# Will this change to a Trainium2 kernel pass its check?

The kernel runs 3 model parts in a row (whispe, codegen350, persimmon) on the 8 cores of one Trainium2 chip. It is written with Tile and Bass and kept as a source tree under src/, which a build step joins into one file. The check builds it, runs it in the instruction-level simulator with the race detector on, and compares the outputs with a reference. The source before the change passes.

## The change

~~~diff
--- a/src/codegen350/mlp.py
+++ b/src/codegen350/mlp.py
@@ -1,5 +1,5 @@
 from src.common.arena import Banks
-from src.common.env import ACT, BF16, F32, P, RANKS
+from src.common.env import ACT, ALU, BF16, F32, P, RANKS
 from src.common.hot import Hot, hidden_jobs
 from src.common.mlp import Partial, hidden, total
 from src.codegen350 import config as C
@@ -26,13 +26,10 @@
         st, x = self.st, self.env.exchange
         yield from self.sum.add([(st.w_o[:, 0, :], st.mix[:, _cols(self.b)])], False, True)
         x.scatter(x.inbox.parts[self.b][:], self.part[:].rearrange("p s f -> p (s f)"))
-def finish(env, st, y0, b, bank):
-    own = slice(b * C.BLOCK, (b + 1) * C.BLOCK)
+def finish(env, st, b, bank):
     ps = env.arena.bank(bank, [P, C.KT, C.BLOCK], F32, "c_sum")
-    total(env, ps[:], env.exchange.inbox.parts[b][:].rearrange("p r (k i) -> p r k i", i=C.BLOCK), env.consts.ident, [y0[:, :, own]])
-    for ct in range(C.KT):
-        env.bias.onto_features("c.b_down", ps[:, ct, :], ct, True)
-    env.nc.vector.tensor_copy(st.y1[:, :, own], ps[:])
+    total(env, ps[:], env.exchange.inbox.parts[b][:].rearrange("p r (k i) -> p r k i", i=C.BLOCK), env.consts.ident)
+    env.nc.vector.tensor_tensor(st.y1[:, :, b * C.BLOCK : (b + 1) * C.BLOCK], ps[:], st.resid[:, b, :, :], op=ALU.add)
 def rows_out(env, st, bank):
     nc, y1 = env.nc, env.exchange.inbox.y1
     ps = env.arena.bank(bank, [C.OWN, C.DIM], BF16, "c_rows")
--- a/src/codegen350/norm_in.py
+++ b/src/codegen350/norm_in.py
@@ -1,4 +1,4 @@
-from src.common.env import F32, P
+from src.common.env import ALU, F32, P
 from src.common.norms import norm_columns
 from src.codegen350 import config as C
 def norm_in(env, st, pool, y0, b, bank):
@@ -6,4 +6,6 @@
     sums = env.arena.bank(bank, [P, 2, C.BLOCK], F32, "c_ln")
     send = lambda _: env.exchange.gather(box.h[b][:].rearrange("p r k i -> p r (k i)"), st.h_own[:, b, :, :].rearrange("p k i -> p (k i)"))
     yield from norm_columns(env, pool, sums, {0: st.h_own[:, b, :, :]}, x, x, C.EPS, send)
+    bias = st.cols.col("b_down").unsqueeze(2).broadcast_to([P, C.KT, C.BLOCK])
+    env.nc.gpsimd.tensor_tensor(st.resid[:, b, :, :], x, bias, op=ALU.add)
 
--- a/src/codegen350/setup.py
+++ b/src/codegen350/setup.py
@@ -10,8 +10,7 @@
     st = State()
     w = lambda n: env.ins["codegen350_" + n]
     sec = env.stream.section("codegen_small")
-    st.rows, st.spans = load_rows(const, sec, {k: w(k) for k in ("g_a", "b_a", "b_up")}, "c", None)
-    env.bias.add_load(sec, "c.b_down", w("b_down"), None)
+    st.rows, st.spans = load_rows(const, sec, {k: w(k) for k in ("g_a", "b_a", "b_up", "b_down")}, "c", None)
     st.tables = {}
     for n in ("cos", "sin"):
         st.tables[n] = const.tile([P, C.TT, C.ROTATED // 2], BF16, name=f"{n}_rows")
@@ -61,6 +60,7 @@
 def place(env, st):
     a = env.arena
     st.h_own = a.place("c.h_own", [P, C.BLOCKS, C.KT, C.BLOCK], BF16)
+    st.resid = a.place("c.resid", [P, C.BLOCKS, C.KT, C.BLOCK], F32)
     st.k, st.mix = (a.place(f"c.{n}", [P, C.TOKENS], BF16) for n in ("k", "mix"))
     st.q = place_queries(env, "c", C.TOKENS)
     st.v = a.place("c.v", [P, C.TT, P], BF16)
--- a/src/common/arena.py
+++ b/src/common/arena.py
@@ -16,8 +16,8 @@
 _P_ACT = _row(_W1["w.w_o"][0], ("p.hid", 4096), ("p.xn_own", 512), ("p.twice", 1024))
 _IN = _row(_end(_W3), ("in.mix0", 1024), ("in.mix1", 512), *[(f"in.h{b}", 4096) for b in BLOCKS], *[(f"in.parts{b}", 4096) for b in BLOCKS], ("in.cols", 1024))
 _FRONT = _row(_end(_IN), *[(f"w.x{t}", 2048) for t in range(6)], ("w.q0", 1536), ("w.q1", 1536), ("w.k", 1536), ("w.v", 1536), ("w.h", 12288))
-_SOFT = _row(_end(_IN), *[(f"w.p{i}", 1536) for i in BLOCKS], *[(f"w.pt{i}", 1536) for i in BLOCKS])
-_C_ACT = _row(_end(_IN), ("c.h_own", 1024), ("c.q0", 1024), ("c.q1", 1024), ("c.k", 1024), ("c.v", 1024), ("c.mix", 1024), ("c.hid", 4096),
+_SOFT = _row(_end(_IN), *[(f"w.p{i}", 1536) for i in range(4)], *[(f"w.pt{i}", 1536) for i in BLOCKS])
+_C_ACT = _row(_end(_IN), ("c.h_own", 1024), ("c.resid", 2048), ("c.q0", 1024), ("c.q1", 1024), ("c.k", 1024), ("c.v", 1024), ("c.mix", 1024), ("c.hid", 4096),
               *[(f"c.p{i}", 1024) for i in range(2)], *[(f"c.pt{i}", 1024) for i in range(2)], ("c.y1", 1024))
 _TABLES = _row(_FRONT["w.h"][0], ("c.wide", 2048))
 _PART = _row(_FRONT["w.h"][0], ("part0", 4096), ("part1", 4096), ("w.rows", 2048), ("c.rows", 2048))
--- a/src/common/mlp.py
+++ b/src/common/mlp.py
@@ -34,8 +34,7 @@
             nc.scalar.copy(dst, src)
         else:
             nc.vector.tensor_copy(dst, src)
-def total(env, ps, parts, ident, more=(), start=True):
-    terms = [parts[:, r, :] for r in range(8)] + list(more)
-    for n, term in enumerate(terms):
-        env.nc.tensor.matmul(ps, ident[:], term, start=start and n == 0, stop=False, skip_group_check=True)
+def total(env, ps, parts, ident, start=True):
+    for r in range(8):
+        env.nc.tensor.matmul(ps, ident[:], parts[:, r], start=start and r == 0, stop=r == 7, skip_group_check=True)
 
--- a/src/common/softmax.py
+++ b/src/common/softmax.py
@@ -14,7 +14,7 @@
 class Pipeline:
     def __init__(self, env, pool, scores, turns, p, pt):
         self.env, self.pool = env, pool
-        self.scores, self.turns, self.p, self.pt = scores, turns, p, pt
+        self.scores, self.turns, self.p, self.pt, self.n = scores, turns, p, pt, 0
     def score(self, u):
         nc, c = self.env.nc, self.env.consts
         u.s = self.scores.take([P, u.keys], F32)
@@ -34,20 +34,24 @@
     def divide(self, u):
         nc = self.env.nc
         nc.vector.reciprocal(u.inv[:], u.total[:])
-        nc.vector.tensor_scalar(u.p[:], u.p[:], u.inv[:], None, op0=ALU.mult)
+        nc.gpsimd.tensor_scalar(u.p[:], u.p[:], u.inv[:], 1.0, op0=ALU.mult, op1=ALU.mult)
     def turn(self, u):
         nc = self.env.nc
         turned = self.turns.take([P, u.tiles, P], BF16)
         for rt in range(u.tiles):
             nc.tensor.transpose(turned[:, rt, :], u.p[:, rt * P : (rt + 1) * P], self.env.consts.ident[:])
         u.pt = self.pt.take([P, u.tiles, P], BF16)
-        nc.scalar.copy(u.pt[:], turned[:])
+        self.n += 1
+        if self.n % 2:
+            nc.scalar.copy(u.pt[:], turned[:])
+        else:
+            nc.vector.tensor_copy(u.pt[:], turned[:])
     def mix(self, u):
         for rt in range(u.tiles):
             self.env.nc.tensor.matmul(u.out()[u.e, :], u.v[:, rt, u.e], u.pt[:, rt, :], start=rt == 0, stop=rt == u.tiles - 1)
     def run(self, units, after, warm=None):
         n, late = len(units), []
-        for i in range(-2, n + 1):
+        for i in range(-2, n + 2):
             if i + 2 < n:
                 self.score(units[i + 2])
             if i < 1:
@@ -59,12 +63,12 @@
             for u in late:
                 after(u)
             late = []
-            if 0 <= i < n:
-                self.turn(units[i])
-            if 0 <= i - 1:
-                self.mix(units[i - 1])
-                late = [units[i - 1]]
-            if late and (late[0].urgent or i == n):
+            if 0 <= i - 1 < n:
+                self.turn(units[i - 1])
+            if 0 <= i - 2:
+                self.mix(units[i - 2])
+                late = [units[i - 2]]
+            if late and (late[0].urgent or i == n + 1):
                 after(late.pop())
             if i > 0:
                 self._warm(warm, i)
--- a/src/schedule.py
+++ b/src/schedule.py
@@ -71,14 +71,15 @@
     return att
 def whispe_attention(env, const, pool, w, c, p, att):
     fold = w_setup.fold(env, w, const)
-    play((att, 2), fold)
-    for _ in range(8):
+    play((att, 3))
+    for _ in range(4):
         play(att, fold)
+    play((att, 5))
     c_setup.widen(env, c)
     merge = w_merge.merge(env, w, pool, 0)
-    play(merge, (att, 2))
+    play(merge, (att, 2), (fold, 3))
     env.consts.warm(env, 8, 5)
-    drain(merge, att, fold)
+    drain(fold, merge, att)
     c_setup.turn(env, c, const)
     p_setup.turn(env, p, const)
     env.consts.table(env, ACT.Gelu_apprx_tanh)
@@ -123,7 +124,7 @@
     drain(queries)
     play((att, 3), add, att, add)
     drain(att)
-    c_mlp.finish(env, c, w.y0, 1, 2)
+    c_mlp.finish(env, c, 1, 2)
     p_setup.place(env, p)
     y1 = c.y1[:, :, 32:64]
     norm = p_norm.norm_in(env, p, pool, y1, 3)
@@ -143,7 +144,7 @@
     p_finish.take_residual(env, p)
     for half in range(2):
         p_mlp.down(env, p, 0, half)
-    c_mlp.finish(env, c, w.y0, 0, 6)
+    c_mlp.finish(env, c, 0, 6)
     c_mlp.rows_out(env, c, 7)
     finish = [p_finish.Finish(env, p, tt, 2 + tt) for tt in range(2)]
     p_mlp.down(env, p, 1, 0)
--- a/src/whispe/attention.py
+++ b/src/whispe/attention.py
@@ -4,7 +4,7 @@
 from src.whispe import config as C
 def attention(env, st, pool, order):
     a, nc, box = env.arena, env.nc, env.exchange.inbox
-    rings = (Ring(a, [f"w.{n}{i}" for i in range(3)]) for n in ("p", "pt"))
+    rings = (Ring(a, [f"w.{n}{i}" for i in range(k)]) for n, k in (("p", 4), ("pt", 3)))
     pipe = Pipeline(env, pool, Banks(a, (0, 2), "w_s"), Banks(a, (4,), "w_t"), *rings)
     units, banks, left = [], {}, [4, 2]
     for qt in order:
@@ -23,5 +23,5 @@
         left[g] -= 1
         if not left[g]:
             env.exchange.scatter(box.mix[g][:], st.mix[g][:].rearrange("p s i -> p (s i)"))
-    return pipe.run(units, after, {-1: 3, 0: 5, **{i: 1 for i in range(1, 12)}})
+    return pipe.run(units, after, {-1: 3, 0: 5, **{i: 1 for i in range(1, 13)}})
 
--- a/src/whispe/merge.py
+++ b/src/whispe/merge.py
@@ -1,4 +1,4 @@
-from src.common.env import ACT, BF16, F32, P
+from src.common.env import ACT, ALU, BF16, F32, P
 from src.common.norms import norm_columns
 from src.whispe import config as C
 def merge(env, st, pool, g):
@@ -23,5 +23,7 @@
     def sent(f):
         b = blocks[f]
         env.exchange.gather(box.h[b][:].rearrange("p r k i -> p r (k i)"), st.h2_own[b][:].rearrange("p k i -> p (k i)"))
+    bias = st.cols.col("b_down").unsqueeze(2).broadcast_to([P, C.KT, last - first])
     yield from norm_columns(env, pool, sums, outs, st.x1[:, :, own], near[:], C.EPS, sent, ACT.Gelu_apprx_tanh if g else ACT.Exp)
+    nc.gpsimd.tensor_tensor(st.x1[:, :, own], st.x1[:, :, own], bias, op=ALU.add)
 
--- a/src/whispe/mlp.py
+++ b/src/whispe/mlp.py
@@ -21,8 +21,6 @@
     own = slice(b * C.BLOCK, (b + 1) * C.BLOCK)
     ps = env.arena.bank(bank, [P, C.KT, C.BLOCK], F32, "w_sum")
     total(env, ps[:], env.exchange.inbox.parts[b][:].rearrange("p r (k i) -> p r k i", i=C.BLOCK), env.consts.ident)
-    for ct in range(C.KT):
-        env.bias.onto_features("w.b_down", ps[:, ct, :], ct, True)
     env.nc.vector.tensor_tensor(st.y0[:, :, own], ps[:], st.x1[:, :, own], op=ALU.add)
 def rows_out(env, st, bank):
     nc, y0 = env.nc, env.exchange.inbox.y0
--- a/src/whispe/norm_in.py
+++ b/src/whispe/norm_in.py
@@ -17,10 +17,11 @@
         nc.gpsimd.tensor_scalar(self.shift[:, one], self.mv[:, tt, 0:1], self.rstd[:, one], -1.0, op0=ALU.mult, op1=ALU.mult)
     def normalize(self, tt):
         nc, one, x = self.env.nc, slice(tt, tt + 1), self.st.x[tt]
-        if tt % 2:
-            nc.gpsimd.tensor_scalar(x[:], x[:], self.rstd[:, one], self.shift[:, one], op0=ALU.mult, op1=ALU.add)
+        if tt in (0, 2):
+            nc.scalar.activation(x[:], x[:], ACT.Identity, bias=self.shift[:, one], scale=self.rstd[:, one])
         else:
-            nc.scalar.activation(x[:], x[:], ACT.Identity, bias=self.shift[:, one], scale=self.rstd[:, one])
+            engine = nc.gpsimd if tt in (1, 3) else nc.vector
+            engine.tensor_scalar(x[:], x[:], self.rstd[:, one], self.shift[:, one], op0=ALU.mult, op1=ALU.add)
     def turn(self, third, warm=0):
         env, nc = self.env, self.env.nc
         self.turned = [self.banks.take([P, C.KT // 2, C.SPAN], BF16) for _ in range(2)]
@@ -33,5 +34,5 @@
         st = self.st
         for kt in range(C.KT):
             affine_columns(self.env, st.h[:, kt, third * C.SPAN : (third + 1) * C.SPAN], self.turned[kt % 2][:, kt // 2, :],
-                           st.gain[:, kt : kt + 1], st.bias[:, kt : kt + 1], "act" if kt % 2 else "dve")
+                           st.gain[:, kt : kt + 1], st.bias[:, kt : kt + 1], "act" if (kt % 4 == 3 if third == 2 else kt % 2) else "dve")
 
--- a/src/whispe/setup.py
+++ b/src/whispe/setup.py
@@ -21,9 +21,8 @@
         t = a.place(f"w.{n}", [P, C.KT, P], BF16)
         sec.add(t, t[:], w(n).rearrange("(p t) n -> p t n", t=C.KT))
         setattr(st, n, t)
-    st.rows, st.spans = load_rows(const, sec, {k: w(k) for k in ("b_q", "b_k", "b_v", "g_m", "b_m", "b_up")}, "w", nc.scalar)
-    for n in ("b_o", "b_down"):
-        env.bias.add_load(sec, f"w.{n}", w(n), None)
+    st.rows, st.spans = load_rows(const, sec, {k: w(k) for k in ("b_q", "b_k", "b_v", "g_m", "b_m", "b_up", "b_down")}, "w", nc.scalar)
+    env.bias.add_load(sec, "w.b_o", w("b_o"), None)
     st.own = a.place("w.own", [C.OWN, C.DIM], BF16)
     own = [bass.ds(env.rank * C.BLOCK + b * C.BLOCK * RANKS, C.BLOCK) for b in range(C.BLOCKS)]
     sec.group(st.own, [(st.own[b * C.BLOCK : (b + 1) * C.BLOCK, :], w("x")[own[b], :]) for b in range(C.BLOCKS)])
@@ -49,7 +48,7 @@
     st.b_up = const.tile([P, C.HT], F32, name="w_b_up")
     env.nc.vector.tensor_tensor(st.b_up[:], ps[:], st.cols.col("b_up"), op=ALU.add)
     yield
-    yield from fold_gain(env, st.w_up, st.cols.col("g_m"), "pool")
+    yield from fold_gain(env, st.w_up, st.cols.col("g_m"))
 def turn_gains(env, st, const):
     st.gain, st.bias = (const.tile([P, C.KT], F32, name=f"w_{n}_a32") for n in ("g", "b"))
     env.nc.vector.tensor_copy(st.gain[:], st.g_a[:])
~~~

## Review

The change adds a tile c.resid of 2048 bytes and a fourth w.p slot in src/common/arena.py, so the tiles behind them in the same two rows, _C_ACT and _SOFT, move. Which address rows exist, and which named tiles share bytes with the moved ones?

~~~text
$ cat -n src/common/arena.py | sed -n '1,80p'
1	from concourse import mybir
2	BANK, FLOAT32 = 2048, mybir.dt.float32
3	BLOCKS = range(3)
4	def _row(base, *items):
5	    out = {}
6	    for name, size in items:
7	        out[name] = (base, size)
8	        base += size
9	    return out
10	def _end(row):
11	    return max(a + n for a, n in row.values())
12	_W1 = _row(0, ("w.w_k", 2048), ("w.w_q", 2048), ("w.w_v", 2048), ("w.w_o", 16384), ("w.w_up", 8192), ("w.w_down", 8192))
13	_W2 = _row(_end(_W1), ("c.w_kqv", 6144), ("c.w_o", 2048), ("c.w_up", 8192), ("c.w_down", 8192))
14	_W3 = _row(_end(_W2), ("p.w_up", 32768), ("p.w_down", 32768))
15	_HID = _row(0, *[(f"w.hid{b}", 2048) for b in BLOCKS])
16	_P_ACT = _row(_W1["w.w_o"][0], ("p.hid", 4096), ("p.xn_own", 512), ("p.twice", 1024))
17	_IN = _row(_end(_W3), ("in.mix0", 1024), ("in.mix1", 512), *[(f"in.h{b}", 4096) for b in BLOCKS], *[(f"in.parts{b}", 4096) for b in BLOCKS], ("in.cols", 1024))
18	_FRONT = _row(_end(_IN), *[(f"w.x{t}", 2048) for t in range(6)], ("w.q0", 1536), ("w.q1", 1536), ("w.k", 1536), ("w.v", 1536), ("w.h", 12288))
19	_SOFT = _row(_end(_IN), *[(f"w.p{i}", 1536) for i in BLOCKS], *[(f"w.pt{i}", 1536) for i in BLOCKS])
20	_C_ACT = _row(_end(_IN), ("c.h_own", 1024), ("c.q0", 1024), ("c.q1", 1024), ("c.k", 1024), ("c.v", 1024), ("c.mix", 1024), ("c.hid", 4096),
21	              *[(f"c.p{i}", 1024) for i in range(2)], *[(f"c.pt{i}", 1024) for i in range(2)], ("c.y1", 1024))
22	_TABLES = _row(_FRONT["w.h"][0], ("c.wide", 2048))
23	_PART = _row(_FRONT["w.h"][0], ("part0", 4096), ("part1", 4096), ("w.rows", 2048), ("c.rows", 2048))
24	_P_PART = _row(_PART["part0"][0], ("part00", 2048), ("part01", 2048), ("part10", 2048), ("part11", 2048))
25	_BACK = _row(_end(_FRONT), ("w.mix0", 1024), ("w.mix1", 512), ("w.x1", 3072), *[(f"w.h2_own{b}", 512) for b in BLOCKS], ("w.y0", 1536), ("w.own", 2048))
26	_P_BACK = _row(_end(_FRONT), ("p.x_flat", 1024), ("p.y2", 1024), ("p.pos0", 1024), ("p.pos1", 1024))
27	PLAN = {**_W1, **_W2, **_W3, **_HID, **_P_ACT, **_IN, **_FRONT, **_SOFT, **_C_ACT, **_TABLES, **_PART, **_P_PART, **_BACK, **_P_BACK}
28	class Arena:
29	    def __init__(self, env, stack):
30	        self.sbuf = stack.enter_context(env.tc.tile_pool(name="arena", bufs=1))
31	        self.psum = stack.enter_context(env.tc.psum_pool(name="banks", bufs=1))
32	    def place(self, name, shape, dtype):
33	        at, size = PLAN[name]
34	        n = {"bfloat16": 2, "float32": 4}[dtype.name]
35	        for d in shape[1:]:
36	            n *= d
37	        assert n <= size, (name, n, size)
38	        return self.sbuf.tile(list(shape), dtype, name=name.replace(".", "_"), offset=at)
39	    def bank(self, first, shape, dtype, name):
40	        return self.psum.tile(list(shape), dtype, name=name, tag=f"bank{first}_{name}", offset=first * BANK)
41	class Banks:
42	    def __init__(self, arena, firsts, name):
43	        self.arena, self.firsts, self.name, self.n = arena, firsts, name, 0
44	    def next(self):
45	        return self.firsts[self.n % len(self.firsts)]
46	    def take(self, shape, dtype):
47	        first = self.next()
48	        self.n += 1
49	        return self.arena.bank(first, shape, dtype, self.name)
50	class Ring:
51	    def __init__(self, arena, names):
52	        self.arena, self.names, self.n = arena, names, 0
53	    def take(self, shape, dtype):
54	        self.n += 1
55	        return self.arena.place(self.names[(self.n - 1) % len(self.names)], shape, dtype)
~~~

Lines 17 to 26 give the rows: c.resid sits at 1024 after the end of _IN, c.y1 moves from 14336 to 16384 and so onto w.k and w.v, and w.pt2 now ends at 10752, inside w.x5. In what order does src/schedule.py place these tiles and play the generators?

~~~text
$ cat -n src/schedule.py | sed -n '1,80p'
1	from src.codegen350 import attention as c_attention
2	from src.codegen350 import mlp as c_mlp
3	from src.codegen350 import norm_in as c_norm
4	from src.codegen350 import qkv as c_qkv
5	from src.codegen350 import setup as c_setup
6	from src.common.env import ACT, BF16, P, RANKS
7	from src.common.exchange import Exchange
8	from src.common.order import chain, drain, play, weave
9	from src.common.stream import Stream
10	from src.common.vectors import BiasRows
11	from src.persimmon import finish as p_finish
12	from src.persimmon import mlp as p_mlp
13	from src.persimmon import norm_in as p_norm
14	from src.persimmon import setup as p_setup
15	from src.whispe import attention as w_attention
16	from src.whispe import merge as w_merge
17	from src.whispe import mlp as w_mlp
18	from src.whispe import norm_in as w_norm
19	from src.whispe import qkv as w_qkv
20	from src.whispe import setup as w_setup
21	def run(env, stack, const, pool):
22	    env.stream, env.bias = Stream(env), BiasRows(env, const, 1024)
23	    w, c, p = w_setup.load(env, const), c_setup.load_small(env, const), p_setup.load_small(env, const)
24	    c_setup.load(env, c)
25	    env.exchange = Exchange(env, stack, 28)
26	    w_setup.place(env, w)
27	    with env.tc.manual_schedule():
28	        env.consts.warm(env, 26)
29	        att = whispe_front(env, const, pool, w)
30	        w_setup.place_hidden(env, w)
31	        whispe_attention(env, const, pool, w, c, p, att)
32	        whispe_mlp(env, const, pool, w, c, p)
33	        down = codegen(env, const, pool, w, c, p)
34	        persimmon(env, w, c, p, down)
35	def part(env, n):
36	    return env.arena.place(f"part{n % 2}", [P, RANKS, 256], BF16)
37	def whispe_front(env, const, pool, w):
38	    norm, project, warm = w_norm.NormIn(env, w, pool), w_qkv.Project(env, w), env.consts.warm
39	    w_setup.turn_gains(env, w, const)
40	    norm.moments(0)
41	    norm.normalize(0)
42	    norm.moments(1)
43	    norm.normalize(1)
44	    for tt in (2, 3, 4):
45	        norm.moments(tt)
46	    norm.turn(0, 2)
47	    warm(env, 2)
48	    norm.affine(0)
49	    w_setup.turn(env, w, const)
50	    norm.normalize(2)
51	    norm.normalize(3)
52	    norm.moments(5)
53	    project.turned("k", 0)
54	    project.turned("q", 0)
55	    project.values(0)
56	    norm.turn(1, 2)
57	    norm.affine(1)
58	    norm.normalize(4)
59	    norm.normalize(5)
60	    project.turned("k", 1)
61	    project.turned("q", 1)
62	    project.values(1)
63	    norm.turn(2, 2)
64	    warm(env, 3)
65	    norm.affine(2)
66	    project.turned("k", 2)
67	    att = w_attention.attention(env, w, pool, (2, 3, 0, 1, 4, 5))
68	    play(att)
69	    project.values(2)
70	    project.turned("q", 2)
71	    return att
72	def whispe_attention(env, const, pool, w, c, p, att):
73	    fold = w_setup.fold(env, w, const)
74	    play((att, 2), fold)
75	    for _ in range(8):
76	        play(att, fold)
77	    c_setup.widen(env, c)
78	    merge = w_merge.merge(env, w, pool, 0)
79	    play(merge, (att, 2))
80	    env.consts.warm(env, 8, 5)
~~~

Open hazards: moved tiles on w.q, w.k, w.v and w.x5; order of att, fold and merge. How does src/whispe/setup.py fold and place?

~~~text
$ cat -n src/whispe/setup.py | sed -n '1,80p'
1	from concourse import bass
2	from src.common.env import ALU, BF16, F32, P, RANKS
3	from src.common.fold import fold_bias, fold_gain
4	from src.common.softmax import place_queries
5	from src.common.vectors import load_rows, turn_rows
6	from src.whispe import config as C
7	class State:
8	    pass
9	def load(env, const):
10	    nc, a = env.nc, env.arena
11	    st = State()
12	    w = lambda n: env.ins["whispe_" + n]
13	    sec = env.stream.section("whispe")
14	    st.x = [a.place(f"w.x{tt}", [P, C.DIM], BF16) for tt in range(C.TT)]
15	    for tt in range(C.TT):
16	        sec.add(st.x[tt], st.x[tt][:], w("x")[tt * P : (tt + 1) * P, :])
17	    st.g_a, st.b_a = (const.tile([P, C.KT], BF16, name=f"w_{n}") for n in ("g_a", "b_a"))
18	    for n in ("g_a", "b_a"):
19	        sec.add(getattr(st, n), getattr(st, n)[:], w(n).rearrange("(p t) -> p t", t=C.KT), nc.scalar)
20	    for n in ("w_k", "w_q", "w_v"):
21	        t = a.place(f"w.{n}", [P, C.KT, P], BF16)
22	        sec.add(t, t[:], w(n).rearrange("(p t) n -> p t n", t=C.KT))
23	        setattr(st, n, t)
24	    st.rows, st.spans = load_rows(const, sec, {k: w(k) for k in ("b_q", "b_k", "b_v", "g_m", "b_m", "b_up")}, "w", nc.scalar)
25	    for n in ("b_o", "b_down"):
26	        env.bias.add_load(sec, f"w.{n}", w(n), None)
27	    st.own = a.place("w.own", [C.OWN, C.DIM], BF16)
28	    own = [bass.ds(env.rank * C.BLOCK + b * C.BLOCK * RANKS, C.BLOCK) for b in range(C.BLOCKS)]
29	    sec.group(st.own, [(st.own[b * C.BLOCK : (b + 1) * C.BLOCK, :], w("x")[own[b], :]) for b in range(C.BLOCKS)])
30	    for n, pieces in (("w_up", 2), ("w_o", 4), ("w_down", 2)):
31	        setattr(st, n, sec.weight(f"w.{n}", w(n), pieces))
32	    sec.issue()
33	    return st
34	def place(env, st):
35	    a, blocks = env.arena, range(C.BLOCKS)
36	    st.h = a.place("w.h", [P, C.KT, C.TOKENS], BF16)
37	    st.k = a.place("w.k", [P, C.TOKENS], BF16)
38	    st.q = place_queries(env, "w", C.TOKENS)
39	    st.v = a.place("w.v", [P, C.TT, P], BF16)
40	    st.mix = [a.place(f"w.mix{g}", [P, RANKS, b - a0], BF16) for g, (a0, b) in enumerate(C.GROUPS)]
41	    st.x1 = a.place("w.x1", [P, C.KT, C.OWN], F32)
42	    st.h2_own = [a.place(f"w.h2_own{b}", [P, C.KT, C.BLOCK], BF16) for b in blocks]
43	    st.y0 = a.place("w.y0", [P, C.KT, C.OWN], BF16)
44	def place_hidden(env, st):
45	    st.hid = [env.arena.place(f"w.hid{b}", [P, C.HT, C.SPAN], BF16) for b in range(C.BLOCKS)]
46	def fold(env, st, const):
47	    ps = env.arena.bank(7, [P, C.HT], F32, "fold")
48	    yield from fold_bias(env, ps, st.w_up, st.cols.exact("b_m"))
49	    st.b_up = const.tile([P, C.HT], F32, name="w_b_up")
50	    env.nc.vector.tensor_tensor(st.b_up[:], ps[:], st.cols.col("b_up"), op=ALU.add)
51	    yield
52	    yield from fold_gain(env, st.w_up, st.cols.col("g_m"), "pool")
53	def turn_gains(env, st, const):
54	    st.gain, st.bias = (const.tile([P, C.KT], F32, name=f"w_{n}_a32") for n in ("g", "b"))
55	    env.nc.vector.tensor_copy(st.gain[:], st.g_a[:])
56	    env.nc.vector.tensor_copy(st.bias[:], st.b_a[:])
57	def turn(env, st, const):
58	    st.cols = turn_rows(env, const, env.arena.bank(7, [P, 128], BF16, "cols"), st.rows, st.spans, "w")
59	    st.b_q = const.tile([P, 1], F32, name="w_b_q")
60	    env.nc.vector.tensor_scalar(st.b_q[:], st.cols.col("b_q"), C.SCALE, None, op0=ALU.mult)
~~~

In src/common/softmax.py, at which step are the scores, the divide, the turn and the mix of one unit issued, and on which engines?

~~~text
$ cat -n src/common/softmax.py | sed -n '1,80p'
1	from src.common.env import ACT, ALU, AXIS, BF16, F32, P
2	CHUNK = 512
3	def place_queries(env, layer, tokens):
4	    out = []
5	    for h in range(2):
6	        out.append(env.arena.place(f"{layer}.q{h}", [P, tokens], BF16))
7	        env.nc.gpsimd.memset(out[h][(1 - h) * P // 2 : (2 - h) * P // 2, :], 0.0)
8	    return out
9	class Unit:
10	    def __init__(self, q, k, v, head, head_dim, qt, keys, causal, out, urgent=False):
11	        self.q, self.k, self.v, self.qt, self.keys, self.causal, self.out, self.urgent = q, k, v, qt, keys, causal, out, urgent
12	        self.e = slice(head * head_dim, (head + 1) * head_dim)
13	        self.tiles = keys // P
14	class Pipeline:
15	    def __init__(self, env, pool, scores, turns, p, pt):
16	        self.env, self.pool = env, pool
17	        self.scores, self.turns, self.p, self.pt = scores, turns, p, pt
18	    def score(self, u):
19	        nc, c = self.env.nc, self.env.consts
20	        u.s = self.scores.take([P, u.keys], F32)
21	        for a in range(0, u.keys, CHUNK):
22	            z = min(u.keys, a + CHUNK)
23	            last = u.causal and z == u.keys
24	            nc.tensor.matmul(u.s[:, a:z], u.q[:, u.qt * P : (u.qt + 1) * P], u.k[:, a:z], start=True, stop=not last, skip_group_check=u.causal)
25	        if u.causal:
26	            nc.tensor.matmul(u.s[:, u.keys - P :], c.ident[:], c.mask[:], start=False, stop=True, skip_group_check=True)
27	    def exp(self, u):
28	        nc = self.env.nc
29	        low, total, inv = (self.pool.tile([P, 1], F32, name=f"sm_{n}", bufs=3) for n in ("low", "sum", "inv"))
30	        nc.vector.reduce_max(low[:], u.s[:], axis=AXIS.X, negate=True)
31	        u.p = self.p.take([P, u.keys], BF16)
32	        nc.scalar.activation(u.p[:], u.s[:], ACT.Exp, bias=low[:], accum_out=total[:])
33	        u.total, u.inv = total, inv
34	    def divide(self, u):
35	        nc = self.env.nc
36	        nc.vector.reciprocal(u.inv[:], u.total[:])
37	        nc.vector.tensor_scalar(u.p[:], u.p[:], u.inv[:], None, op0=ALU.mult)
38	    def turn(self, u):
39	        nc = self.env.nc
40	        turned = self.turns.take([P, u.tiles, P], BF16)
41	        for rt in range(u.tiles):
42	            nc.tensor.transpose(turned[:, rt, :], u.p[:, rt * P : (rt + 1) * P], self.env.consts.ident[:])
43	        u.pt = self.pt.take([P, u.tiles, P], BF16)
44	        nc.scalar.copy(u.pt[:], turned[:])
45	    def mix(self, u):
46	        for rt in range(u.tiles):
47	            self.env.nc.tensor.matmul(u.out()[u.e, :], u.v[:, rt, u.e], u.pt[:, rt, :], start=rt == 0, stop=rt == u.tiles - 1)
48	    def run(self, units, after, warm=None):
49	        n, late = len(units), []
50	        for i in range(-2, n + 1):
51	            if i + 2 < n:
52	                self.score(units[i + 2])
53	            if i < 1:
54	                self._warm(warm, i)
55	            if 0 <= i + 1 < n:
56	                self.exp(units[i + 1])
57	            if 0 <= i < n:
58	                self.divide(units[i])
59	            for u in late:
60	                after(u)
61	            late = []
62	            if 0 <= i < n:
63	                self.turn(units[i])
64	            if 0 <= i - 1:
65	                self.mix(units[i - 1])
66	                late = [units[i - 1]]
67	            if late and (late[0].urgent or i == n):
68	                after(late.pop())
69	            if i > 0:
70	                self._warm(warm, i)
71	            yield i
72	    def _warm(self, warm, i):
73	        self.env.consts.warm(self.env, (warm or {}).get(i, 0), self.turns.next())
~~~

In src/whispe/attention.py, which units are built, in which order, and when does after() copy and scatter the mix?

~~~text
$ cat -n src/whispe/attention.py | sed -n '1,40p'
1	from src.common.arena import Banks, Ring
2	from src.common.env import ALU, F32, P
3	from src.common.softmax import Pipeline, Unit
4	from src.whispe import config as C
5	def attention(env, st, pool, order):
6	    a, nc, box = env.arena, env.nc, env.exchange.inbox
7	    rings = (Ring(a, [f"w.{n}{i}" for i in range(3)]) for n in ("p", "pt"))
8	    pipe = Pipeline(env, pool, Banks(a, (0, 2), "w_s"), Banks(a, (4,), "w_t"), *rings)
9	    units, banks, left = [], {}, [4, 2]
10	    for qt in order:
11	        for h in range(C.HEADS_HERE):
12	            units.append(Unit(st.q[h], st.k, st.v, h, C.HEAD_DIM, qt, C.TOKENS, False, lambda qt=qt: mixed(qt), h and qt in (order[3], order[-1])))
13	    def mixed(qt):
14	        if qt not in banks:
15	            banks[qt] = a.bank(6, [P, P], F32, "w_m")
16	        return banks[qt]
17	    def after(u):
18	        if u.e.start == 0:
19	            return
20	        g, b, first = u.qt // 4, u.qt // 2 % 2, u.qt % 2 * 4
21	        out, src = st.mix[g][:, first : first + 4, b * C.BLOCK : (b + 1) * C.BLOCK], mixed(u.qt)[:].rearrange("p (s i) -> p s i", s=4)
22	        nc.vector.tensor_scalar(out, src, st.cols.col("b_v"), None, op0=ALU.add)
23	        left[g] -= 1
24	        if not left[g]:
25	            env.exchange.scatter(box.mix[g][:], st.mix[g][:].rearrange("p s i -> p (s i)"))
26	    return pipe.run(units, after, {-1: 3, 0: 5, **{i: 1 for i in range(1, 12)}})
~~~

In src/whispe/merge.py, which bank, which tile and which blocks does each of the two merges touch before the new addition of b_down to x1?

~~~text
$ cat -n src/whispe/merge.py | sed -n '1,40p'
1	from src.common.env import ACT, BF16, F32, P
2	from src.common.norms import norm_columns
3	from src.whispe import config as C
4	def merge(env, st, pool, g):
5	    nc, box = env.nc, env.exchange.inbox
6	    first, last = C.GROUPS[g]
7	    own = slice(first, last)
8	    y = env.arena.bank(7, [P, C.KT, last - first], F32, "w_y")
9	    for ct in range(C.KT):
10	        nc.tensor.matmul(y[:, ct, :], st.own[:, ct * P : (ct + 1) * P], env.consts.ident[: C.OWN, own], start=ct == 0, stop=False, skip_group_check=True)
11	    for ct in range(C.KT):
12	        env.bias.onto_features("w.b_o", y[:, ct, :], ct, False)
13	    yield
14	    for ct in range(C.KT):
15	        for r in range(C.KT):
16	            nc.tensor.matmul(y[:, ct, :], st.w_o[:, r, ct * P : (ct + 1) * P], box.mix[g][:, r, :], start=False, stop=r == C.KT - 1, skip_group_check=True)
17	    near = pool.tile([P, C.KT, last - first], BF16, name="x1_near", bufs=1)
18	    nc.vector.tensor_copy(near[:], y[:])
19	    nc.scalar.copy(st.x1[:, :, own], y[:])
20	    sums = env.arena.bank(5, [P, 2, last - first], F32, "w_ln")
21	    blocks = {f - first: f // C.BLOCK for f in range(first, last, C.BLOCK)}
22	    outs = {f: st.h2_own[b][:] for f, b in reversed(blocks.items())}
23	    def sent(f):
24	        b = blocks[f]
25	        env.exchange.gather(box.h[b][:].rearrange("p r k i -> p r (k i)"), st.h2_own[b][:].rearrange("p k i -> p (k i)"))
26	    yield from norm_columns(env, pool, sums, outs, st.x1[:, :, own], near[:], C.EPS, sent, ACT.Gelu_apprx_tanh if g else ACT.Exp)
~~~

Pipeline.turn of unit i-1 now comes after exp of unit i+1, in the same step. With a p ring of two slots, exp of unit i+1 takes the slot of unit i-1 before that unit is turned. src/whispe/attention.py gets four slots; how many rings and units does src/codegen350/attention.py have?

~~~text
$ cat -n src/codegen350/attention.py | sed -n '1,50p'
1	from src.common.arena import Banks, Ring
2	from src.common.env import F32, P
3	from src.common.softmax import Pipeline, Unit
4	from src.codegen350 import config as C
5	def attention(env, st, pool, blocks):
6	    a, nc = env.arena, env.nc
7	    rings = (Ring(a, [f"c.{n}{i}" for i in range(2)]) for n in ("p", "pt"))
8	    pipe = Pipeline(env, pool, Banks(a, (0, 1), "c_s"), Banks(a, (2,), "c_t"), *rings)
9	    units, banks = [], {}
10	    for b in blocks:
11	        for qt in (2 * b + 1, 2 * b):
12	            for h in range(C.HEADS_HERE):
13	                units.append(Unit(st.q[h], st.k, st.v, h, C.HEAD_DIM, qt, (qt + 1) * P, True, lambda qt=qt: mixed(qt), h == 1))
14	    def mixed(qt):
15	        if qt // 2 not in banks:
16	            banks[qt // 2] = a.bank(3, [P, 2, P], F32, "c_m")
17	        return banks[qt // 2][:, qt % 2, :]
18	    def after(u):
19	        if u.e.start:
20	            nc.vector.tensor_copy(st.mix[:, u.qt * P : (u.qt + 1) * P], u.out())
21	    return pipe.run(units, after, {-1: 2, 0: 2})
~~~

Lines 7 and 11 to 13 of src/codegen350/attention.py show two slots c.p0 and c.p1 and, for one block, two values of qt with C.HEADS_HERE units each (four if that is 2), so exp of unit 2 takes the slot of unit 0 before turn of unit 0. What does docs/ say on tiles placed with an offset and on use after reuse?

~~~text
$ grep -rnE 'offset=|stale|reuse|recycl|released|manual_schedule|deadlock' docs
(library or docs, not printed)
~~~

The grep pointed to docs/trainium-docs/programming-models/02-tile.md lines 48 to 65 for tiles placed by hand. What happens when the older tile is accessed after the newer one is written?

~~~text
$ cat -n docs/trainium-docs/programming-models/02-tile.md | sed -n '20,68p'
(library or docs, not printed)
~~~

Line 48 says a first write waits for the last use of tiles written earlier on those bytes, and line 62 names a deadlock at the compile where a single instruction has one tile as input and, as output, a different tile that lies on the same bytes. So exp of unit 2 on scalar waits for turn of unit 0 on tensor. Does manual_schedule keep order per engine or over all engines, and what do lines 182 to 205 of docs/trainium-docs/programming-models/02-tile.md say on slots and on cycles?

~~~text
$ cat -n docs/trainium-docs/programming-models/02-tile.md | sed -n '182,206p'
(library or docs, not printed)
~~~

Rules, for a manual_schedule region, here without engines= (src/schedule.py line 27): the written order holds for each engine on its own, and the build ends in a deadlock where an instruction waits for a pool slot whose only release is written further down on its own engine. For c.p0 the two are on different engines: scalar needs it at exp(2), tensor frees it at turn(0). A second hazard: fold and merge both take bank 7, and fold now gets 4 plays before merge. How many yields precede its last use of the bank?

~~~text
$ cat -n src/common/fold.py | sed -n '1,40p'
1	from src.common.env import ALU, P
2	def fold_bias(env, ps, w, bias):
3	    k_tiles = w.shape[1]
4	    for t in range(w.shape[2] // P):
5	        for kt in range(k_tiles):
6	            env.nc.tensor.matmul(ps[:, t : t + 1], w[:, kt, t * P : (t + 1) * P], bias[:, kt : kt + 1], start=kt == 0, stop=kt == k_tiles - 1)
7	        yield
8	def fold_gain(env, w, gain, engine="dve"):
9	    for kt in range(w.shape[1]):
10	        if engine == "pool":
11	            env.nc.gpsimd.tensor_scalar(w[:, kt, :], w[:, kt, :], gain[:, kt : kt + 1], 1.0, op0=ALU.mult, op1=ALU.mult)
12	        else:
13	            env.nc.vector.tensor_scalar(w[:, kt, :], w[:, kt, :], gain[:, kt : kt + 1], None, op0=ALU.mult)
14	        yield
15	def scale_high(env, w, gain):
16	    half = w.shape[1] // 2
17	    for kt in range(half, 2 * half):
18	        env.nc.gpsimd.tensor_scalar(w[:, kt, :], w[:, kt, :], gain[:, kt : kt + 1], 1.0, op0=ALU.mult, op1=ALU.mult)
19	        yield
20	def add_high(env, w, gain):
21	    half = w.shape[1] // 2
22	    for kt in range(half):
23	        env.nc.vector.scalar_tensor_tensor(w[:, kt, :], w[:, kt, :], gain[:, kt : kt + 1], w[:, kt + half, :], op0=ALU.mult, op1=ALU.add)
24	        yield
~~~

Which values do the sizes KT, HT, OWN, BLOCK, BLOCKS, GROUPS and their like have, so that steps and tile bytes can be computed?

~~~text
$ grep -rnE '^ *[A-Z_, ]+ = ' src
src/common/arena.py:3:BLOCKS = range(3)
src/common/arena.py:15:_HID = _row(0, *[(f"w.hid{b}", 2048) for b in BLOCKS])
src/common/arena.py:16:_P_ACT = _row(_W1["w.w_o"][0], ("p.hid", 4096), ("p.xn_own", 512), ("p.twice", 1024))
src/common/arena.py:17:_IN = _row(_end(_W3), ("in.mix0", 1024), ("in.mix1", 512), *[(f"in.h{b}", 4096) for b in BLOCKS], *[(f"in.parts{b}", 4096) for b in BLOCKS], ("in.cols", 1024))
src/common/arena.py:18:_FRONT = _row(_end(_IN), *[(f"w.x{t}", 2048) for t in range(6)], ("w.q0", 1536), ("w.q1", 1536), ("w.k", 1536), ("w.v", 1536), ("w.h", 12288))
src/common/arena.py:19:_SOFT = _row(_end(_IN), *[(f"w.p{i}", 1536) for i in BLOCKS], *[(f"w.pt{i}", 1536) for i in BLOCKS])
src/common/arena.py:20:_C_ACT = _row(_end(_IN), ("c.h_own", 1024), ("c.q0", 1024), ("c.q1", 1024), ("c.k", 1024), ("c.v", 1024), ("c.mix", 1024), ("c.hid", 4096),
src/common/arena.py:22:_TABLES = _row(_FRONT["w.h"][0], ("c.wide", 2048))
src/common/arena.py:23:_PART = _row(_FRONT["w.h"][0], ("part0", 4096), ("part1", 4096), ("w.rows", 2048), ("c.rows", 2048))
src/common/arena.py:24:_P_PART = _row(_PART["part0"][0], ("part00", 2048), ("part01", 2048), ("part10", 2048), ("part11", 2048))
src/common/arena.py:25:_BACK = _row(_end(_FRONT), ("w.mix0", 1024), ("w.mix1", 512), ("w.x1", 3072), *[(f"w.h2_own{b}", 512) for b in BLOCKS], ("w.y0", 1536), ("w.own", 2048))
src/common/arena.py:26:_P_BACK = _row(_end(_FRONT), ("p.x_flat", 1024), ("p.y2", 1024), ("p.pos0", 1024), ("p.pos1", 1024))
src/common/arena.py:27:PLAN = {**_W1, **_W2, **_W3, **_HID, **_P_ACT, **_IN, **_FRONT, **_SOFT, **_C_ACT, **_TABLES, **_PART, **_P_PART, **_BACK, **_P_BACK}
src/common/stream.py:3:RING = 26
src/common/mlp.py:2:SPAN, BLOCK = 256, 32
src/common/consts.py:3:MASKED = -1e30
src/common/env.py:3:ALU, ACT = mybir.AluOpType, mybir.ActivationFunctionType
src/common/env.py:4:AXIS = mybir.AxisListType
src/common/env.py:5:RANKS, P = 8, 128
src/common/exchange.py:4:GROUPS = [list(range(RANKS))]
src/common/softmax.py:2:CHUNK = 512
src/common/norms.py:2:CHUNK = 512
src/whispe/config.py:1:ALL = ("core_a", "core_b", "hbm")
src/whispe/config.py:2:TOKENS, DIM, HEADS, HEAD_DIM, HIDDEN = 768, 1024, 16, 64, 4096
src/whispe/config.py:3:EPS, SCALE = 1e-5, 0.125
src/whispe/config.py:4:HEADS_HERE = 2
src/whispe/config.py:5:BLOCK, BLOCKS = 32, 3
src/whispe/config.py:6:SPAN = 256
src/whispe/config.py:7:OWN = BLOCK * BLOCKS
src/whispe/config.py:8:GROUPS = ((0, 64), (64, 96))
src/whispe/config.py:9:KT = DIM // 128
src/whispe/config.py:10:HT = HIDDEN // 8 // 128
src/whispe/config.py:11:TT = TOKENS // 128
src/whispe/config.py:12:HALF = TOKENS // 2
src/whispe/config.py:13:SHARDS = {
src/persimmon/config.py:1:ALL = ("core_a", "core_b", "hbm")
src/persimmon/config.py:2:TOKENS, DIM, HIDDEN, EPS = 256, 2048, 8192, 1e-5
src/persimmon/config.py:3:HALF = 1024
src/persimmon/config.py:4:BLOCK = 32
src/persimmon/config.py:5:KH = HALF // 128
(62 lines in all)
~~~

In src/common/fold.py fold_bias yields once per 128 columns; HT = 4096 / 8 / 128 = 4, so four plays of fold stop before the b_up addition reads bank 7. Does the build accept merge writing bank 7 with that read still ahead?

## Verdict

1. whispe fold takes bank 7, yields four times in fold_bias (HT = 4), and reads the bank with a vector tensor_tensor on its fifth play. Before, 1 + 8 = 9 plays preceded merge; now 4 do, so that read is unwritten when merge starts.
2. merge's first tensor matmul writes w_y in bank 7 and must wait for that vector read, by the tile offset rule.
3. Attention has played 1 + 3 + 4 + 5 = 13 steps, i = -2 to 10. The next two are 11 and 12. In step 11 tensor issues mix(9) behind merge's matmul. In step 12 after(9) is a vector tensor_scalar that reads mix(9); turn(11), the twelfth turn, also copies on vector from transposes. Both stand on vector ahead of fold's addition, played afterwards. manual_schedule keeps each engine's order: tensor waits for vector, vector for tensor, a cycle.
4. codegen350 keeps two p slots: exp(2) on scalar waits for turn(0) on tensor, now written after it. In the lines read nothing ahead of turn(0) needs exp(2), so no cycle was found.
5. c.y1 (16384 to 17408) lies on w.k and w.v, w.pt2 on w.x4 and w.x5; src/schedule.py places them after the older uses, and Tile adds waits.
6. The stream and exchange sources were not opened, so their counts stay open. Step 3 weighs most: deadlock at build.

Forecast: deadlock.

## The check

~~~text
tile_stack_whispe_codegen350_persimmon.py: 33 modules, 1277 lines
E   concourse.bass_interp.DeadlockException: Deadlock detected!
E   Tile w_y_943 (needed by I-944, InstMatmult from src/whispe/merge.py:10) is waiting for a slot of tag 'bank7_w_y' of pool 'banks' (bufs=1); live tiles on the bytes of that tag's free slots: fold_668.
E   If tiles on the same bytes must be live at the same time, give one of them other bytes, for example with offset= or a larger ring window.
Core 0 deadlocked waiting for tile slot w_y_943 (space=PSUM, bytes=262144, tag=Some("bank7_w_y_banks_105")) in I-944
(cores stuck: [0]; every core's waits and its program are in check.log)
1 failed
~~~

## Finding the cause

The message answers the question: w_y of src/whispe/merge.py line 10 waits for bank 7, still held by fold_668, so the build refuses. Where does src/schedule.py now play fold before merge, and which lines would take one more play?

~~~text
$ grep -rnE 'fold|play\(\(att|merge' src/schedule.py
16:from src.whispe import merge as w_merge
73:    fold = w_setup.fold(env, w, const)
74:    play((att, 3))
76:        play(att, fold)
77:    play((att, 5))
79:    merge = w_merge.merge(env, w, pool, 0)
80:    play(merge, (att, 2), (fold, 3))
82:    drain(fold, merge, att)
90:    fold = c_setup.fold(env, c, const)
92:        play((fold, 3))
93:    merge = w_merge.merge(env, w, pool, 1)
94:    play(merge)
97:            play((fold, 2), merge)
98:    drain(merge, fold)
100:    up, p_fold = w_mlp.up(env, w, 2), p_setup.fold(env, p, const)
101:    play((p_fold, 2), (up, 4))
104:    play((p_fold, 1), norm[1], (p_fold, 2), norm[1], p_fold)
107:    play(norm[0], p_fold, norm[0], p_fold)
108:    drain(norm[0], p_fold, w_mlp.down(env, w, 2, part(env, 0)))
125:    play((att, 3), add, att, add)
~~~

Lines 73 to 80 show four plays of fold (lines 75 and 76, a loop of four) before merge is played at line 80, and play((att, 5)) occurs once, at line 77. Does one more play of fold before merge let the build order bank 7, and does the rest of the change then pass?

The message names w_y of src/whispe/merge.py line 10 waiting for the bytes of fold_668 in bank 7. In src/whispe/setup.py, fold issues four column groups through fold_bias, one yield each, and only the fifth play issues the vector addition that reads the bank. The change cut the plays of fold before merge from nine to four and put (fold, 3) behind (att, 2) at line 80 of src/schedule.py. The merge matmul holds tensor until that addition. Steps 11 and 12 of attention, written between, give vector work, after(9) and the copy of turn(11), that needs tensor work behind the matmul, and vector reaches the fold addition only after it. Under manual_schedule the two engines wait on each other.

~~~diff
--- a/src/schedule.py
+++ b/src/schedule.py
@@ -74,7 +74,7 @@
     play((att, 3))
     for _ in range(4):
         play(att, fold)
-    play((att, 5))
+    play(fold, (att, 5))
     c_setup.widen(env, c)
     merge = w_merge.merge(env, w, pool, 0)
     play(merge, (att, 2), (fold, 3))
~~~

The fifth play of fold now issues the read of bank 7 before the five attention steps and before merge, so w_y should get its bank. The build should order the kernel, and the check should likely pass; the remaining doubt is the two p slots of codegen350, for which no cycle was found.

~~~text
tile_stack_whispe_codegen350_persimmon.py: 33 modules, 1277 lines
Relative error of output 0 in the simulator: 3.471e-03
Relative error of output 1 in the simulator: 5.095e-03
Relative error of output 2 in the simulator: 5.961e-03
1 passed
~~~

## Why

The build of the changed kernel stopped in Tile's scheduler: w_y (src/whispe/merge.py line 10) waited for bank 7, where fold_668 was still live. In src/whispe/setup.py the fifth play of fold issues the vector addition that reads this bank; the change played fold four times before merge and left the fifth behind two attention steps. By the written order, vector work there, after(9) and the copy of turn(11), needed tensor work behind merge's matmul, which closes the cycle. One more play of fold before merge made the check pass; the runs do not separate the late read from the attention steps between. Before the change and in the version that passed, whispe fold's read of bank 7 was written before the first merge's matmuls; in the version that failed it came after, behind attention steps.

Read before the verdict: src/common/arena.py:1-80, src/schedule.py:1-80, src/whispe/setup.py:1-80, src/common/softmax.py:1-80, src/whispe/attention.py:1-40, src/whispe/merge.py:1-40, src/codegen350/attention.py:1-50, docs/trainium-docs/programming-models/02-tile.md:20-68, docs/trainium-docs/programming-models/02-tile.md:182-206, src/common/fold.py:1-40.
